# Will this change to a Trainium2 kernel pass its check?

The kernel runs 3 model parts in a row (gptneo, yuan, nllbd) on the 8 cores of one Trainium2 chip. It is written with Tile and Bass and kept as a source tree under src/, which a build step joins into one file. The check builds it, runs it in the instruction-level simulator with the race detector on, and compares the outputs with a reference. The source before the change passes.

## The change

~~~diff
--- a/src/common/layout.py
+++ b/src/common/layout.py
@@ -38,7 +38,7 @@
     "w_up3": (96 * K, 8 * K, "part", "mlp"),
     "w_down3": (104 * K, 8 * K, "part", "mlp"),
     **{f"w_att3_{i}": (136 * K + 2 * K * i, 2 * K, "values", "cross") for i in range(6)},
-    "mem": (112 * K, 6 * K, "sum1", "memory"),
+    "mem": (112 * K, 6 * K, "values", "memory"),
     "mem_t": (118 * K, 6 * K, "memory", "ln2"),
     "kc_t": (124 * K, 768, "cross", "cross"),
     "vc": (124 * K + 768, 768, "cross", "crossmix"),
@@ -109,8 +109,8 @@
     "y0": (0, 1, "sum0", "sum0"),
     "h_t0": (0, 1, "qkv", "qkv"),
     "h_t1": (1, 1, "qkv", "qkv"),
-    "qk": (2, 1, "qkv", "qkv"),
-    "v": (3, 1, "qkv", "qkv"),
+    "qk": (2, 1, "qkv", "rope"),
+    "v": (3, 1, "qkv", "keys2"),
     "q_t": (0, 1, "rope", "rope"),
     "s_t": (0, 1, "keys2", "probs"),
     "s": (1, 1, "probs", "probs"),
--- a/src/nllbd/weights.py
+++ b/src/nllbd/weights.py
@@ -19,15 +19,15 @@
     env.stream.group(k.rows3, [(k.rows3[:, i, :], row(n)) for i, n in enumerate(("b_o", "b_co", "b_down"))], sync)
 def first(env):
     env.w_att = [env.sbuf(f"w_att3_{i}", [P, KT, P]) for i in range(len(ATT))]
+    env.mem = env.sbuf("mem", [P, RT, D])
     _attention(env, "w_q", "w_k", "w_v")
+    env.stream.load(env.mem, env.ins["nllbd_mem"][:, :].rearrange("(r p) d -> p r d", p=P))
 def second(env, arrived):
     env.stream.hold(arrived)
-    env.mem = env.sbuf("mem", [P, RT, D])
-    env.stream.load(env.mem, env.ins["nllbd_mem"][:, :].rearrange("(r p) d -> p r d", p=P))
     env.w_o3 = _full(env, "w_o", "w_o3")
-    _attention(env, "w_ck", "w_cv", "w_cq")
 def third(env, arrived):
     env.stream.hold(arrived)
+    _attention(env, "w_ck", "w_cv", "w_cq")
     env.w_co3 = _full(env, "w_co", "w_co3")
     env.w_up3 = env.sbuf("w_up3", [P, KT, HID])
     env.stream.load(env.w_up3, _rows(env, "w_up"))
--- a/src/schedule.py
+++ b/src/schedule.py
@@ -35,14 +35,17 @@
             vals.load(c)
         warm(env, k, "warm_qkv", 12)
         q = qkv.project(env, k, y0)
+        qkv.scale(env, k, q)
         cache.turn(5)
         qkv.turn(env, k, q)
+        for c in (6, 7):
+            cache.turn(c)
+        qkv.operand(env, k, q)
         outproj.own_columns(env, y0)
         probs.prepare(env, k)
         outproj.loads(env)
         for c in (6, 7):
             vals.load(c)
-            cache.turn(c)
         env.stream.store(env.outs[0][:, :], y0[:].rearrange("p r f -> p (r f)"))
         s_t = scores.begin(env)
         for c in range(8):
@@ -55,14 +58,14 @@
         mix = vals.run(p)
         sent0 = outproj.partial(env, xch, mix, 0)
         part1 = outproj.partial_sums(env, mix, 1)
-        warm(env, k, "warm_part", 12)
+        warm(env, k, "warm_part", 11)
         y1 = outproj.total(env, k, xch, sent0, 0)
         sent1 = outproj.send(xch, part1, 1)
         nllbd_weights.second(env, y1)
-        warm(env, k, "warm_ln1", 22)
+        warm(env, k, "warm_ln1", 26)
         res, heads = selfattn.run(env, k, xch, y1)
         mem = memory.turn(env, k)
-        warm(env, k, "warm_mix", 6)
+        warm(env, k, "warm_mix", 7)
         nllbd_weights.third(env, heads)
         selfattn.finish(env, k, res, heads)
         memory.keys_values(env, k, mem)
--- a/src/yuan/qkv.py
+++ b/src/yuan/qkv.py
@@ -26,41 +26,41 @@
     out = Query()
     out.qk, out.v_acc, out.rstd, out.rstd_q = qk, v, rstd, rstd_q
     return out
+def scale(env, k, out):
+    out.s = env.sbuf("qk_s", [P, 4, 2, 64], F32)
+    flat = out.s[:].rearrange("p h c e -> p (h c e)")
+    for at, rstd in ((0, out.rstd_q), (256, out.rstd)):
+        env.nc.scalar.activation(out=flat[:, at : at + 256], in_=out.qk[:, at : at + 256], func=ACT.Copy, scale=rstd)
 def turn(env, k, out):
-    nc, qk, v, rstd, rstd_q = env.nc, out.qk, out.v_acc, out.rstd, out.rstd_q
-    s = env.sbuf("qk_s", [P, 4, 2, 64], F32)
-    s_flat = s[:].rearrange("p h c e -> p (h c e)")
-    nc.scalar.activation(out=s_flat[:, 0:256], in_=qk[:, 0:256], func=ACT.Copy, scale=rstd_q)
-    nc.scalar.activation(out=s_flat[:, 256:512], in_=qk[:, 256:512], func=ACT.Copy, scale=rstd)
-    out.v = env.sbuf("v_new", [P, HEADS, P], F32)
-    nc.vector.tensor_scalar(
-        out=out.v[:].rearrange("p h e -> p (h e)"), in0=v[:], scalar1=rstd, scalar2=None, op0=ALU.mult
-    )
-    rot = _turn(env, k, s)
-    q = env.sbuf("q_bf", [P, HEADS, P])
-    nc.vector.tensor_copy(out=q[:], in_=rot[:, 0:2, :])
-    turned = env.psum("q_t", [P, HEADS, P], BF16)
-    for head in range(HEADS):
-        nc.tensor.transpose(turned[:, head, :], q[:, head, :], k.ident[:])
-    out.q_t = env.sbuf("q_t", [P, HEADS, P])
-    nc.vector.tensor_copy(out=out.q_t[:], in_=turned[:])
-    out.s_new = k.stat[:, 32:34]
-    dots = env.sbuf("dot_junk", [P, P], F32)
-    for head in range(HEADS):
-        nc.vector.tensor_tensor_reduce(
-            out=dots[:], in0=rot[:, head, :], in1=rot[:, 2 + head, :], scale=1.0, scalar=0.0, op0=ALU.mult, op1=ALU.add,
-            accum_out=k.stat[:, 32 + head : 33 + head],
-        )
-def _turn(env, k, s):
     nc = env.nc
     cos, sin = env.sbuf("qk_cos", [P, 4, 2, 64], F32), env.sbuf("qk_sin", [P, 4, 2, 64], F32)
     for i, t in enumerate((cos, sin)):
         trig = k.trig[:, i, :].unsqueeze(1).to_broadcast([P, 8, 64])
         nc.vector.tensor_tensor(
-            out=t[:].rearrange("p h c e -> p (h c) e"), in0=s[:].rearrange("p h c e -> p (h c) e"), in1=trig, op=ALU.mult
+            out=t[:].rearrange("p h c e -> p (h c) e"), in0=out.s[:].rearrange("p h c e -> p (h c) e"), in1=trig,
+            op=ALU.mult,
         )
-    rot = env.sbuf("qk_rot", [P, 4, P], F32)
-    nc.vector.tensor_tensor(out=rot[:, :, 0:64], in0=cos[:, :, 0, :], in1=sin[:, :, 1, :], op=ALU.subtract)
-    nc.vector.tensor_tensor(out=rot[:, :, 64:128], in0=cos[:, :, 1, :], in1=sin[:, :, 0, :], op=ALU.add)
-    return rot
+    out.rot = env.sbuf("qk_rot", [P, 4, P], F32)
+    nc.vector.tensor_tensor(out=out.rot[:, :, 0:64], in0=cos[:, :, 0, :], in1=sin[:, :, 1, :], op=ALU.subtract)
+    nc.vector.tensor_tensor(out=out.rot[:, :, 64:128], in0=cos[:, :, 1, :], in1=sin[:, :, 0, :], op=ALU.add)
+    out.q = env.sbuf("q_bf", [P, HEADS, P])
+    nc.vector.tensor_copy(out=out.q[:], in_=out.rot[:, 0:2, :])
+def operand(env, k, out):
+    nc = env.nc
+    turned = env.psum("q_t", [P, HEADS, P], BF16)
+    for head in range(HEADS):
+        nc.tensor.transpose(turned[:, head, :], out.q[:, head, :], k.ident[:])
+    out.q_t = env.sbuf("q_t", [P, HEADS, P])
+    nc.vector.tensor_copy(out=out.q_t[:], in_=turned[:])
+    out.v = env.sbuf("v_new", [P, HEADS, P], F32)
+    nc.vector.tensor_scalar(
+        out=out.v[:].rearrange("p h e -> p (h e)"), in0=out.v_acc[:], scalar1=out.rstd, scalar2=None, op0=ALU.mult
+    )
+    out.s_new = k.stat[:, 32:34]
+    dots = env.sbuf("dot_junk", [P, P], F32)
+    for head in range(HEADS):
+        nc.vector.tensor_tensor_reduce(
+            out=dots[:], in0=out.rot[:, head, :], in1=out.rot[:, 2 + head, :], scale=1.0, scalar=0.0, op0=ALU.mult,
+            op1=ALU.add, accum_out=k.stat[:, 32 + head : 33 + head],
+        )
 
~~~

## Review

The diff moves the SBUF phase of mem, the PSUM phases of qk and v, the weight loads and the split of qkv.turn. How does src/common/layout.py define places and phases, and which entries overlap mem?

~~~text
$ cat -n src/common/layout.py | sed -n '1,80p'
1	K = 1024
2	STAGES = (
3	    "load", "norm", "up", "down", "keys0", "sum0", "keys1", "qkv", "rope", "keys2", "probs", "values", "part", "sum1",
4	    "ln1", "self", "selfmix", "memory", "ln2", "cross", "crossmix", "ln3", "mlp", "final",
5	)
6	BUFFERS = {
7	    **{f"g_up{i}": (8 * K * i, 8 * K, "load", "up") for i in range(4)},
8	    **{f"g_down{i}": (32 * K + 8 * K * i, 8 * K, "load", "down") for i in range(4)},
9	    "x0": (104 * K, 2 * K, "load", "norm"),
10	    "x1": (106 * K, 2 * K, "load", "norm"),
11	    "xn": (108 * K, 4 * K, "norm", "norm"),
12	    "h": (112 * K, 4 * K, "norm", "up"),
13	    "hid": (116 * K, 2 * K, "up", "down"),
14	    "part": (118 * K, 4 * K, "down", "sum0"),
15	    **{f"w_{n}": (128 * K + 8 * K * i, 8 * K, "load", "qkv") for i, n in enumerate("qkv")},
16	    "y0_t": (112 * K, 4 * K, "qkv", "qkv"),
17	    "sq_junk": (116 * K, 4 * K, "qkv", "qkv"),
18	    "qk_s": (116 * K, 2 * K, "rope", "rope"),
19	    "qk_cos": (118 * K, 2 * K, "rope", "rope"),
20	    "qk_sin": (120 * K, 2 * K, "rope", "rope"),
21	    "qk_rot": (122 * K, 2 * K, "rope", "rope"),
22	    **{f"k_raw{i}": (152 * K + 8 * K * i, 8 * K, "load", "keys0") for i in range(3)},
23	    **{f"k_raw{i}": (56 * K - 8 * K * (i - 3), 8 * K, "keys0", "keys1") for i in (3, 4)},
24	    **{f"k_raw{i}": (152 * K + 8 * K * (i - 5), 8 * K, "sum0", "keys2") for i in (5, 6, 7)},
25	    **{f"k_t{i}": (64 * K + 8 * K * i, 8 * K, "keys0" if i < 5 else "keys1" if i < 6 else "keys2", "keys2") for i in range(8)},
26	    "s_t": (112 * K, 1 * K, "probs", "probs"),
27	    "p": (113 * K, 1 * K, "probs", "probs"),
28	    "spread": (148 * K, 4 * K, "rope", "probs"),
29	    "p_blk": (118 * K, 4 * K, "probs", "values"),
30	    "zeros": (205 * K + 512, 1 * K, "load", "final"),
31	    **{f"v_raw{i}": (8 * K * i, 8 * K, "qkv", "values") for i in range(8)},
32	    "w_o": (128 * K, 8 * K, "keys2", "sum1"),
33	    "mix_t": (125 * K + 512, 512, "values", "part"),
34	    "yo_part0": (32 * K, 2 * K, "part", "sum1"),
35	    "yo_part1": (34 * K, 2 * K, "part", "sum1"),
36	    "w_o3": (64 * K, 16 * K, "part", "selfmix"),
37	    "w_co3": (80 * K, 16 * K, "part", "crossmix"),
38	    "w_up3": (96 * K, 8 * K, "part", "mlp"),
39	    "w_down3": (104 * K, 8 * K, "part", "mlp"),
40	    **{f"w_att3_{i}": (136 * K + 2 * K * i, 2 * K, "values", "cross") for i in range(6)},
41	    "mem": (112 * K, 6 * K, "sum1", "memory"),
42	    "mem_t": (118 * K, 6 * K, "memory", "ln2"),
43	    "kc_t": (124 * K, 768, "cross", "cross"),
44	    "vc": (124 * K + 768, 768, "cross", "crossmix"),
45	    "rows3": (152 * K, 6 * K, "probs", "final"),
46	    "xn3": (0, 2 * K, "self", "mlp"),
47	    "h3": (2 * K, 2 * K, "self", "mlp"),
48	    "q3_t": (4 * K, 256, "self", "cross"),
49	    "k3_t": (4 * K + 256, 256, "self", "self"),
50	    "v3": (4 * K + 512, 256, "self", "selfmix"),
51	    "mix3": (4 * K + 768, 256, "selfmix", "crossmix"),
52	    "p3": (5 * K, 3 * K, "self", "crossmix"),
53	    "pn3": (8 * K, 1536, "self", "crossmix"),
54	    "pt3": (10 * K, 1536, "selfmix", "crossmix"),
55	    "hid3": (12 * K, 1 * K, "mlp", "mlp"),
56	    "part3": (13 * K, 2 * K, "mlp", "final"),
57	    "blk3": (15 * K, 256, "final", "final"),
58	    "res_b": (16 * K, 2 * K, "mlp", "mlp"),
59	    "x_blk": (203 * K, 512, "load", "sum0"),
60	    "y0_blk": (203 * K + 512, 512, "sum0", "qkv"),
61	    "y0_own": (203 * K, 512, "qkv", "crossmix"),
62	    "y1_blk0": (204 * K, 256, "sum1", "sum1"),
63	    "y1_blk1": (204 * K + 256, 256, "sum1", "crossmix"),
64	    "v_new": (206 * K + 512, 1 * K, "qkv", "probs"),
65	    "q_bf": (124 * K, 512, "rope", "rope"),
66	    "q_t": (204 * K + 512, 512, "qkv", "keys2"),
67	    "pv_new": (122 * K, 512, "probs", "values"),
68	    "dot_junk": (124 * K + 512, 512, "rope", "rope"),
69	    "stat": (205 * K, 256, "load", "final"),
70	    "rx_gptneo_parts": (176 * K, 4 * K, "load", "final"),
71	    "rx_gptneo_y": (180 * K, 4 * K, "load", "final"),
72	    "rx_yuan_parts0": (184 * K, 2 * K, "load", "final"),
73	    "rx_yuan_y0": (186 * K, 2 * K, "load", "final"),
74	    "rx_yuan_parts1": (188 * K, 2 * K, "load", "final"),
75	    "rx_yuan_y1": (190 * K, 2 * K, "load", "final"),
76	    "rx_nllbd_self": (192 * K, 2 * K, "load", "final"),
77	    "rx_nllbd_cross": (194 * K, 2 * K, "load", "final"),
78	    "rx_nllbd_parts": (196 * K, 2 * K, "load", "final"),
79	    "rx_nllbd_y": (198 * K, 2 * K, "load", "final"),
80	    "ident": (200 * K, 256, "load", "final"),
~~~

BUFFERS in src/common/layout.py gives a fixed place and a first and last stage to each SBUF tensor: k_t6 starts at 112 K and k_t7 at 120 K, 8 K each, beside qk_rot at 122 K and q_bf at 124 K. The change now turns chunks 6 and 7 before operand reads those two. The same table shows mem at 112 K for 6 K, which the change advances from stage sum1 to stage values, beside s_t at 112 K and p at 113 K. Which lines in src/ create tensors from the table or refer to BUFFERS and STAGES?

~~~text
$ grep -rnE 'BUFFERS|STAGES|def sbuf|def psum|BANKS|tile_pool|release|layout' src
src/common/arena.py:1:from src.common.layout import BANKS, BUFFERS, STAGES
src/common/arena.py:5:    order = {s: i for i, s in enumerate(STAGES)}
src/common/arena.py:6:    rows = [("sbuf", n, *r) for n, r in BUFFERS.items()] + [("psum", n, *r) for n, r in BANKS.items()]
src/common/arena.py:18:    def sbuf(self, name, shape, dtype):
src/common/arena.py:19:        at, size = BUFFERS[name][:2]
src/common/arena.py:25:    def psum(self, name, shape, dtype):
src/common/arena.py:26:        bank = BANKS[name][0]
src/common/layout.py:2:STAGES = (
src/common/layout.py:6:BUFFERS = {
src/common/layout.py:99:BANKS = {
src/common/env.py:22:    def sbuf(self, name, shape, dtype=BF16):
src/common/env.py:24:    def psum(self, name, shape, dtype=F32):
src/common/exchange.py:2:BUFFERS = {
src/common/exchange.py:20:        self.rx = {n: self.env.sbuf("rx_" + n, s, BF16) for n, s in BUFFERS.items()}
~~~

The grep showed src/common/arena.py reading both tables. Hazards so far: k_t7 over qk_rot and q_bf, mem over s_t and p. How does src/common/arena.py place tensors, and does it check anything beyond the table?

~~~text
$ cat -n src/common/arena.py | sed -n '1,60p'
1	from src.common.layout import BANKS, BUFFERS, STAGES
2	BANK = 2048
3	SIZE = {"float32": 4, "bfloat16": 2}
4	def check():
5	    order = {s: i for i, s in enumerate(STAGES)}
6	    rows = [("sbuf", n, *r) for n, r in BUFFERS.items()] + [("psum", n, *r) for n, r in BANKS.items()]
7	    for i, (kind, name, at, size, first, last) in enumerate(rows):
8	        assert order[first] <= order[last], name
9	        for kind2, name2, at2, size2, first2, last2 in rows[:i]:
10	            bytes_meet = kind == kind2 and at < at2 + size2 and at2 < at + size
11	            lives_meet = order[first] <= order[last2] and order[first2] <= order[last]
12	            assert not (bytes_meet and lives_meet), f"{name} and {name2} share {kind} bytes while both live"
13	class Arena:
14	    def __init__(self, tc, stack):
15	        check()
16	        self._sbuf = stack.enter_context(tc.sbuf_pool(name="arena", bufs=1))
17	        self._psum = stack.enter_context(tc.psum_pool(name="banks", bufs=1))
18	    def sbuf(self, name, shape, dtype):
19	        at, size = BUFFERS[name][:2]
20	        need = SIZE[dtype.name] if hasattr(dtype, "name") else 4
21	        for n in shape[1:]:
22	            need *= n
23	        assert need <= size, f"{name} needs {need} bytes, the plan has {size}"
24	        return self._sbuf.tile(list(shape), dtype, name=name, tag=name, offset=at)
25	    def psum(self, name, shape, dtype):
26	        bank = BANKS[name][0]
27	        return self._psum.tile(list(shape), dtype, name=name, tag=name, offset=bank * BANK)
~~~

The table lookup is in arena.py, and the diff touches src/schedule.py around lines 35 and 55. In what order does the unchanged schedule issue chunk turns, value loads, the projection, probabilities, memory and weight loads?

~~~text
$ cat -n src/schedule.py | sed -n '1,80p'
1	from src.common import consts, exchange
2	from src.common.warm import prepare, warm
3	from src.gptneo import combine, down, prologue, up
4	from src.nllbd import cross, final, memory, mlp, selfattn
5	from src.nllbd import weights as nllbd_weights
6	from src.yuan import keys, outproj, probs, qkv, scores, values
7	def run(env):
8	    with env.tc.manual_schedule(), exchange.Exchange(env) as xch:
9	        k = consts.loads(env)
10	        cache = keys.Keys(env, k)
11	        vals = values.Values(env, k)
12	        prologue.loads(env)
13	        for c in range(3):
14	            cache.load(c)
15	        qkv.loads(env)
16	        consts.own_columns(env, k)
17	        consts.build(env, k)
18	        prepare(env, k)
19	        h = prologue.norm(env, k)
20	        k.vecs1.finish(k)
21	        consts.trig(env, k)
22	        hid = up.run(env, k, h)
23	        part = down.run(env, hid)
24	        for c in (3, 4):
25	            cache.load(c)
26	        parts = combine.send(env, xch, part)
27	        for c in range(3):
28	            cache.turn(c)
29	        for c in (5, 6, 7):
30	            cache.load(c)
31	        y0 = combine.total(env, k, xch, parts)
32	        for c in (3, 4):
33	            cache.turn(c)
34	        for c in range(6):
35	            vals.load(c)
36	        warm(env, k, "warm_qkv", 12)
37	        q = qkv.project(env, k, y0)
38	        cache.turn(5)
39	        qkv.turn(env, k, q)
40	        outproj.own_columns(env, y0)
41	        probs.prepare(env, k)
42	        outproj.loads(env)
43	        for c in (6, 7):
44	            vals.load(c)
45	            cache.turn(c)
46	        env.stream.store(env.outs[0][:, :], y0[:].rearrange("p r f -> p (r f)"))
47	        s_t = scores.begin(env)
48	        for c in range(8):
49	            scores.chunk(env, q, cache, s_t, c)
50	        nllbd_weights.small(env, k)
51	        p = probs.run(env, k, q, s_t)
52	        k.gains3.finish()
53	        k.vecs3.finish(k)
54	        nllbd_weights.first(env)
55	        mix = vals.run(p)
56	        sent0 = outproj.partial(env, xch, mix, 0)
57	        part1 = outproj.partial_sums(env, mix, 1)
58	        warm(env, k, "warm_part", 12)
59	        y1 = outproj.total(env, k, xch, sent0, 0)
60	        sent1 = outproj.send(xch, part1, 1)
61	        nllbd_weights.second(env, y1)
62	        warm(env, k, "warm_ln1", 22)
63	        res, heads = selfattn.run(env, k, xch, y1)
64	        mem = memory.turn(env, k)
65	        warm(env, k, "warm_mix", 6)
66	        nllbd_weights.third(env, heads)
67	        selfattn.finish(env, k, res, heads)
68	        memory.keys_values(env, k, mem)
69	        heads = cross.run(env, k, xch, res, mem)
70	        y1b = outproj.total(env, k, xch, sent1, 1)
71	        for i, y in enumerate((y1, y1b)):
72	            env.stream.store(env.outs[1][:, i * 1024 : (i + 1) * 1024], y[:].rearrange("p r f -> p (r f)"))
73	        warm(env, k, "warm_csoft", 12)
74	        cross.finish(env, k, res, heads)
75	        warm(env, k, "warm_ln3", 9)
76	        part = mlp.run(env, k, res)
77	        warm(env, k, "warm_last", 13)
78	        final.run(env, k, xch, part)
~~~

The old schedule ran qkv.turn whole before the turns of chunks 6 and 7 and the loads of values 6 and 7. Where does src/yuan/keys.py allocate k_raw, k_t and their PSUM bank, and which engines read and write them?

~~~text
$ cat -n src/yuan/keys.py | sed -n '1,50p'
1	from src.common.env import BF16, P
2	from src.common.stream import SHORT
3	from src.common.turn import copy
4	from src.yuan.config import CHUNK, CHUNKS, E, G, SUB, U
5	ENGINES = (0, 1, 0, 0, 1, 0, 1, 0)
6	def groups_of(cache):
7	    return cache[:, :, :, :].rearrange("b k s e -> (b k s e)").rearrange("(i p x) -> p i x", p=P, x=U * E)
8	class Keys:
9	    def __init__(self, env, k):
10	        self.env, self.k = env, k
11	        self.src = groups_of(env.ins["yuan_k_past"])
12	        self.raw, self.k_t = {}, []
13	    def load(self, c):
14	        raw = self.raw[c] = self.env.sbuf(f"k_raw{c}", [P, CHUNK, U, E])
15	        flat = raw[:].rearrange("p i u e -> p i (u e)")
16	        self.env.stream.loads(raw, [(flat[:, i, :], self.src[:, c * CHUNK + i, :]) for i in range(CHUNK)], SHORT)
17	    def turn(self, c):
18	        nc, raw = self.env.nc, self.raw[c]
19	        self.k_t.append(self.env.sbuf(f"k_t{c}", [P, CHUNK, G, P]))
20	        for i in range(CHUNK):
21	            turn = c * CHUNK + i
22	            bank = self.env.psum(f"k_t{turn % 4}", [P, G, U, SUB], BF16)
23	            for u in range(U):
24	                nc.tensor.transpose(bank[:, :, u, :], raw[:, i, u, :], self.k.ident[:])
25	            copy(self.env, ENGINES[turn % 8], self.k_t[c][:, i, :, :], bank[:].rearrange("p g u s -> p g (u s)"))
~~~

Keys.turn allocates k_t6 and k_t7 before its copies; in the new order operand still reads q_bf and rot. Arena.sbuf passes an offset and a tag to tile() of a pool with bufs=1, so overlap between tags depends on the library. Which docs lines state what happens when tiles with an explicit offset overlap, and how a later read of the older tile is treated?

~~~text
$ grep -rnE 'offset|[Oo]verlap|[Rr]elease|[Dd]eadlock' docs
(library or docs, not printed)
~~~

docs/SKILL.md line 167 names offset=N and line 169 points to 02-tile.md on waits. Which lines of 02-tile.md state the rule for placed tiles, released slots and program order?

~~~text
$ grep -rnE 'offset=|released|[Dd]eadlock|placed tile' docs/trainium-docs/programming-models/02-tile.md
(library or docs, not printed)
~~~

The grep pointed to 02-tile.md lines 48 to 65 and 206: the first write of a tile placed with offset= is held until the last use of tiles written earlier on its bytes, and under manual_schedule the compile stops if an instruction waits for a pool slot that nothing but a later instruction of its own engine would free. Keys.turn picks the engine of each copy by ENGINES[turn % 8] with CHUNK turns per chunk. Line 25 of src/yuan/keys.py passes an engine index to copy, imported from src/common/turn.py. Which engine does index 0 name, and which index 1?

~~~text
$ cat -n src/common/turn.py | sed -n '1,40p'
1	from src.common.env import ACT, ALU, BF16, P
2	def turn_columns(env, k, out, x, banks, gain=None, bias=None):
3	    nc = env.nc
4	    n = out.shape[1]
5	    half = n // 2
6	    cols = x.rearrange("t (p j) -> t j p", j=n)
7	    for b, name in enumerate(banks):
8	        bank = env.psum(name, [P, half, P], BF16)
9	        for j in range(half):
10	            nc.tensor.transpose(bank[:, j, :], cols[:, b * half + j, :], k.ident[:])
11	        for j in range(half):
12	            kt = b * half + j
13	            one = None if gain is None else gain[:, kt : kt + 1]
14	            two = None if bias is None else bias[:, kt : kt + 1]
15	            scale_shift(env, b, out[:, kt, :], bank[:, j, :], one, two)
16	def scale_shift(env, turn, out, in_, gain, bias):
17	    nc = env.nc
18	    if turn % 2:
19	        nc.scalar.activation(
20	            out=out, in_=in_, func=ACT.Identity, scale=1.0 if gain is None else gain, bias=0.0 if bias is None else bias
21	        )
22	    elif bias is None:
23	        nc.vector.tensor_scalar(out=out, in0=in_, scalar1=gain, scalar2=None, op0=ALU.mult)
24	    elif gain is None:
25	        nc.vector.tensor_scalar(out=out, in0=in_, scalar1=bias, scalar2=None, op0=ALU.add)
26	    else:
27	        nc.vector.tensor_scalar(out=out, in0=in_, scalar1=gain, scalar2=bias, op0=ALU.mult, op1=ALU.add)
28	def copy(env, turn, out, in_):
29	    if turn % 2:
30	        env.nc.scalar.copy(out=out, in_=in_)
31	    else:
32	        env.nc.vector.tensor_copy(out=out, in_=in_)
~~~

copy(0) is vector and copy(1) scalar. Remaining sizes: what are CHUNK, G, SEQS and HEADS in src/yuan/config.py, so that the turn that meets qk_rot's bytes is known?

~~~text
$ cat -n src/yuan/config.py | sed -n '1,30p'
1	ALL = ("core_a", "core_b", "hbm")
2	SHARDS = {
3	    "yuan_w_q": (None, ALL),
4	    "yuan_w_k": (None, ALL),
5	    "yuan_w_v": (None, ALL),
6	    "yuan_w_o": (ALL, None),
7	    "yuan_k_past": (None, ALL, None, None),
8	    "yuan_v_past": (None, ALL, None, None),
9	}
10	D, HEADS, E, S, B = 2048, 2, 128, 128, 128
11	KT = D // 128
12	EPS = 1e-6
13	SCALE = 0.088388348
14	SEQS = 4
15	G, U, SUB = SEQS * HEADS, SEQS * HEADS, 128 // (SEQS * HEADS)
16	GROUPS = B // SEQS
17	CHUNK = 4
18	CHUNKS = GROUPS // CHUNK
~~~

CHUNK is 4, so chunk 7 (turns 28 to 31) takes ENGINES 1, 0, 1, 0. The other open hazard is the early mem load over s_t and p. The mem tile at 112 K would now be written before vals.run, beside s_t at 112 K and p at 113 K, which BUFFERS closes at probs. In src/yuan/probs.py, what are the last uses of these two tiles?

~~~text
$ cat -n src/yuan/probs.py | sed -n '1,65p'
1	from src.common.env import ACT, ALU, AXIS, F32, P
2	from src.common.softmax import exp_row, minus_max
3	from src.common.turn import copy
4	from src.yuan.config import GROUPS, HEADS, SEQS, SUB, U
5	class Probs:
6	    pass
7	def prepare(env, k):
8	    nc = env.nc
9	    k.spread = env.sbuf("spread", [P, HEADS, U, SEQS, HEADS, SUB])
10	    nc.gpsimd.memset(k.spread[:].rearrange("p k u a h s -> p (k u a h s)"), 0.0)
11	    k.place = env.sbuf("place", [P, SEQS], F32)
12	    nc.vector.tensor_reduce(
13	        out=k.place[:], in_=k.ident_f[:].rearrange("p (i a) -> p a i", a=SEQS), axis=AXIS.X, op=ALU.add
14	    )
15	def run(env, k, q, s_t):
16	    nc, stat = env.nc, k.stat
17	    turned = env.sbuf("s_t", [P, HEADS, P], F32)
18	    nc.vector.tensor_copy(out=turned[:], in_=s_t[:])
19	    s = env.psum("s", [P, HEADS, P])
20	    for head in range(HEADS):
21	        nc.tensor.transpose(s[:, head, :], turned[:, head, :], k.ident_f[:])
22	    shift, total, new, inv = stat[:, 34:36], stat[:, 36:38], stat[:, 38:40], stat[:, 40:42]
23	    minus_max(env, shift, s[:], q.s_new)
24	    p = env.sbuf("p", [P, HEADS, P], F32)
25	    for head in range(HEADS):
26	        exp_row(env, p[:, head, :], s[:, head, :], shift[:, head : head + 1], total[:, head : head + 1])
27	    nc.vector.tensor_tensor(out=new, in0=q.s_new, in1=shift, op=ALU.add)
28	    nc.scalar.activation(out=new, in_=new, func=ACT.Exp)
29	    nc.vector.tensor_tensor(out=total, in0=total, in1=new, op=ALU.add)
30	    nc.vector.reciprocal(out=inv, in_=total)
31	    nc.vector.tensor_tensor(out=new, in0=new, in1=inv, op=ALU.mult)
32	    placed = stat[:, 42:50].rearrange("p (h a) -> p h a", h=HEADS)
33	    for head in range(HEADS):
34	        nc.vector.tensor_scalar(
35	            out=placed[:, head, :], in0=k.place[:], scalar1=inv[:, head : head + 1], scalar2=None, op0=ALU.mult
36	        )
37	    for head in range(HEADS):
38	        nc.vector.tensor_tensor(
39	            out=k.spread[:, head, :, :, head, :],
40	            in0=p[:, head, :].rearrange("p (u s) -> p u s", u=U).unsqueeze(2).to_broadcast([P, U, SEQS, SUB]),
41	            in1=placed[:, head, :].unsqueeze(1).unsqueeze(3).to_broadcast([P, U, SEQS, SUB]),
42	            op=ALU.mult,
43	        )
44	    out = Probs()
45	    out.pv = env.sbuf("pv_new", [P, HEADS, P])
46	    for head in range(HEADS):
47	        nc.scalar.activation(
48	            out=out.pv[:, head, :], in_=q.v[:, head, :], func=ACT.Copy, scale=new[:, head : head + 1]
49	        )
50	    out.blk = env.sbuf("p_blk", [P, U, GROUPS, SEQS * HEADS])
51	    for b in range(U // 2):
52	        bank = env.psum(f"p_t{b}", [P, 2, HEADS, P])
53	        for u in range(2):
54	            for head in range(HEADS):
55	                nc.tensor.matmul(
56	                    bank[:, u, head, :], k.spread[:, head, 2 * b + u, :, :, :].rearrange("p a h s -> p (a h s)"),
57	                    k.ident[:], start=True, stop=True,
58	                )
59	        copy(
60	            env, b, out.blk[:, 2 * b : 2 * b + 2, :, :].rearrange("p u i (a h) -> p u (i a) h", h=HEADS),
61	            bank[:].rearrange("p u h b -> p u b h"),
62	        )
63	    return out
~~~

probs.run shows vector as last reader of p through spread, ahead of the mem load. The deciding lines are those of k_t7 against qk_rot: does the changed kernel stop on that cycle of waits?

## Verdict

1. Altered: chunks 6 and 7 are turned between qkv.turn and the new operand; mem loads at another point.
2. Before: qkv.turn had used qk_rot, q_bf and dot_junk for the last time before cache.turn(7), so k_t7's wait on its bytes could be met.
3. Now: k_t7 is 120 K to 128 K; qk_rot is 122 K to 124 K. Each turn writes G*128*2 = 8*256 = 2 K, so turn 29 (7*4 + 1) writes qk_rot's bytes; ENGINES[29 % 8 = 5] is 0, vector. Tile makes that write wait for qk_rot's last use, the dot products in operand, which stand later on vector. That closes a cycle.
4. arena.check compares declared stages, and the table still says rope for these tiles, so it likely accepts.
5. k_t6 (112 K to 120 K) meets qk_s and qk_cos, last used in turn: closed.
6. mem meets s_t and p, read in probs.run before first: closed.

Forecast: deadlock.

## The check

~~~text
tile_stack_gptneo_yuan_nllbd.py: 33 modules, 1143 lines
E   concourse.bass_interp.DeadlockException: Deadlock detected!
E   Tile k_t7_987 (needed by I-997, InstTensorCopy from src/common/turn.py:30) is waiting for a slot of tag 'k_t7' (without tag= or offset=, a tile's tag is its name) of pool 'arena' (bufs=1); live tiles on the bytes of that tag's free slots: qk_rot_941.
E   If tiles on the same bytes must be live at the same time, give one of them other bytes, for example with offset= or a larger ring window.
Core 0 deadlocked waiting for tile slot k_t7_987 (space=SB, bytes=1048576, tag=Some("k_t7_arena_95")) in I-997
Core 0 deadlocked waiting for tile slot k_t7_987 (space=SB, bytes=1048576, tag=Some("k_t7_arena_95")) in I-1007
(cores stuck: [0]; every core's waits and its program are in check.log)
1 failed
~~~

## Finding the cause

The check confirmed the deadlock: k_t7 waits for its slot while qk_rot is live, first at I-997, on scalar by turn.py line 30, so at turn 28, one turn sooner than the forecast's turn 29. What does check.log say about I-1007, and which instructions stand blocked behind it?

~~~text
$ grep -rnE 'I-1007|I-997|qk_rot|q_bf|dot_junk' check.log
2:Core 0, ins I-1017, InstTensorCopy from src/common/turn.py:30 deadlocked waiting for instruction I-997, InstTensorCopy from src/common/turn.py:30 to start in instruction I-1017
3:Core 0, ins I-1027, InstTensorCopy from src/common/turn.py:32 deadlocked waiting for instruction I-1007, InstTensorCopy from src/common/turn.py:32 to start in instruction I-1027
6:Core 0, ins I-1036, InstCustomDveAnt from src/yuan/qkv.py:62 deadlocked waiting for instruction I-997, InstTensorCopy from src/common/turn.py:30 to start in instruction I-1036
25210:Core 0, ins I-1288, InstMatmult from src/yuan/scores.py:9 deadlocked waiting for instruction I-997, InstTensorCopy from src/common/turn.py:30 to complete in instruction I-1288
25436:Core 0, ins I-1289, InstMatmult from src/yuan/scores.py:9 deadlocked waiting for instruction I-997, InstTensorCopy from src/common/turn.py:30 to complete in instruction I-1289
25663:Core 0, ins I-1290, InstMatmult from src/yuan/scores.py:9 deadlocked waiting for instruction I-997, InstTensorCopy from src/common/turn.py:30 to complete in instruction I-1290
25891:Core 0, ins I-1291, InstMatmult from src/yuan/scores.py:9 deadlocked waiting for instruction I-997, InstTensorCopy from src/common/turn.py:30 to complete in instruction I-1291
26120:Core 0, ins I-1292, InstMatmult from src/yuan/scores.py:9 deadlocked waiting for instruction I-997, InstTensorCopy from src/common/turn.py:30 to complete in instruction I-1292
26350:Core 0, ins I-1293, InstMatmult from src/yuan/scores.py:9 deadlocked waiting for instruction I-997, InstTensorCopy from src/common/turn.py:30 to complete in instruction I-1293
26581:Core 0, ins I-1294, InstMatmult from src/yuan/scores.py:9 deadlocked waiting for instruction I-997, InstTensorCopy from src/common/turn.py:30 to complete in instruction I-1294
26813:Core 0, ins I-1295, InstMatmult from src/yuan/scores.py:9 deadlocked waiting for instruction I-997, InstTensorCopy from src/common/turn.py:30 to complete in instruction I-1295
27047:Core 0, ins I-1296, InstMatmult from src/yuan/scores.py:9 deadlocked waiting for instruction I-1007, InstTensorCopy from src/common/turn.py:32 to complete in instruction I-1296
27281:Core 0, ins I-1297, InstMatmult from src/yuan/scores.py:9 deadlocked waiting for instruction I-1007, InstTensorCopy from src/common/turn.py:32 to complete in instruction I-1297
27516:Core 0, ins I-1298, InstMatmult from src/yuan/scores.py:9 deadlocked waiting for instruction I-1007, InstTensorCopy from src/common/turn.py:32 to complete in instruction I-1298
27752:Core 0, ins I-1299, InstMatmult from src/yuan/scores.py:9 deadlocked waiting for instruction I-1007, InstTensorCopy from src/common/turn.py:32 to complete in instruction I-1299
27989:Core 0, ins I-1300, InstMatmult from src/yuan/scores.py:9 deadlocked waiting for instruction I-1007, InstTensorCopy from src/common/turn.py:32 to complete in instruction I-1300
[cut]
~~~

The message asks for other bytes for one of the tiles. The change put qk_rot and q_bf across the turn of chunk 7, live from rope to keys2, and dot_junk after that turn, in keys2; the three take 3 K. Which entries of the tables start between 128 K and 152 K, and in which stages?

~~~text
$ grep -rnE '\((12[89]|13[0-9]|14[0-9]|15[01]) \* K' src/common/layout.py
15:    **{f"w_{n}": (128 * K + 8 * K * i, 8 * K, "load", "qkv") for i, n in enumerate("qkv")},
28:    "spread": (148 * K, 4 * K, "rope", "probs"),
32:    "w_o": (128 * K, 8 * K, "keys2", "sum1"),
40:    **{f"w_att3_{i}": (136 * K + 2 * K * i, 2 * K, "values", "cross") for i in range(6)},
~~~

The tiles of the rotation could also be used outside qkv.py. Which lines in src/ name qk_rot, q_bf, dot_junk, qk_s, qk_cos or qk_sin, so that the last use of each is known for a new place?

~~~text
$ grep -rnE 'qk_rot|q_bf|dot_junk|qk_s\b|qk_cos|qk_sin|out\.rot|out\.q\b' src
src/common/layout.py:18:    "qk_s": (116 * K, 2 * K, "rope", "rope"),
src/common/layout.py:19:    "qk_cos": (118 * K, 2 * K, "rope", "rope"),
src/common/layout.py:20:    "qk_sin": (120 * K, 2 * K, "rope", "rope"),
src/common/layout.py:21:    "qk_rot": (122 * K, 2 * K, "rope", "rope"),
src/common/layout.py:65:    "q_bf": (124 * K, 512, "rope", "rope"),
src/common/layout.py:68:    "dot_junk": (124 * K + 512, 512, "rope", "rope"),
src/yuan/qkv.py:30:    out.s = env.sbuf("qk_s", [P, 4, 2, 64], F32)
src/yuan/qkv.py:36:    cos, sin = env.sbuf("qk_cos", [P, 4, 2, 64], F32), env.sbuf("qk_sin", [P, 4, 2, 64], F32)
src/yuan/qkv.py:43:    out.rot = env.sbuf("qk_rot", [P, 4, P], F32)
src/yuan/qkv.py:44:    nc.vector.tensor_tensor(out=out.rot[:, :, 0:64], in0=cos[:, :, 0, :], in1=sin[:, :, 1, :], op=ALU.subtract)
src/yuan/qkv.py:45:    nc.vector.tensor_tensor(out=out.rot[:, :, 64:128], in0=cos[:, :, 1, :], in1=sin[:, :, 0, :], op=ALU.add)
src/yuan/qkv.py:46:    out.q = env.sbuf("q_bf", [P, HEADS, P])
src/yuan/qkv.py:47:    nc.vector.tensor_copy(out=out.q[:], in_=out.rot[:, 0:2, :])
src/yuan/qkv.py:52:        nc.tensor.transpose(turned[:, head, :], out.q[:, head, :], k.ident[:])
src/yuan/qkv.py:60:    dots = env.sbuf("dot_junk", [P, P], F32)
src/yuan/qkv.py:63:            out=dots[:], in0=out.rot[:, head, :], in1=out.rot[:, 2 + head, :], scale=1.0, scalar=0.0, op0=ALU.mult,
~~~

Lines 15, 28, 32 and 40 of layout.py are what the pattern found from 128 K to 152 K: w_k ends at qkv, w_o stops at 136 K, spread starts at 148 K, w_att3 starts at values. The tiles' users were found in qkv.py alone. Do the three tiles at 136 K to 139 K break the cycle?

The message names k_t7, which needs its slot at I-997 (scalar copy, turn.py line 30) while qk_rot is live on the same bytes. The message also shows I-1007 waiting for that slot; the check.log lines give I-1007 as a vector copy (turn.py line 32) and show I-1036, the dot product at qkv.py line 62, waiting for I-997. k_t7 covers 120 K to 128 K; qk_rot, q_bf and dot_junk cover 122 K to 125 K. The change moved the turn of chunk 7 ahead of qkv.operand, which holds the last uses of qk_rot and q_bf and writes dot_junk. So the copies wait for the dot products, and these stand behind them. The layout kept rope as the only stage of the three tiles, so arena.check saw no overlap with keys2.

~~~diff
--- a/src/common/layout.py
+++ b/src/common/layout.py
@@ -18,7 +18,7 @@
     "qk_s": (116 * K, 2 * K, "rope", "rope"),
     "qk_cos": (118 * K, 2 * K, "rope", "rope"),
     "qk_sin": (120 * K, 2 * K, "rope", "rope"),
-    "qk_rot": (122 * K, 2 * K, "rope", "rope"),
+    "qk_rot": (136 * K, 2 * K, "rope", "keys2"),
     **{f"k_raw{i}": (152 * K + 8 * K * i, 8 * K, "load", "keys0") for i in range(3)},
     **{f"k_raw{i}": (56 * K - 8 * K * (i - 3), 8 * K, "keys0", "keys1") for i in (3, 4)},
     **{f"k_raw{i}": (152 * K + 8 * K * (i - 5), 8 * K, "sum0", "keys2") for i in (5, 6, 7)},
@@ -62,10 +62,10 @@
     "y1_blk0": (204 * K, 256, "sum1", "sum1"),
     "y1_blk1": (204 * K + 256, 256, "sum1", "crossmix"),
     "v_new": (206 * K + 512, 1 * K, "qkv", "probs"),
-    "q_bf": (124 * K, 512, "rope", "rope"),
+    "q_bf": (138 * K, 512, "rope", "keys2"),
     "q_t": (204 * K + 512, 512, "qkv", "keys2"),
     "pv_new": (122 * K, 512, "probs", "values"),
-    "dot_junk": (124 * K + 512, 512, "rope", "rope"),
+    "dot_junk": (138 * K + 512, 512, "keys2", "keys2"),
     "stat": (205 * K, 256, "load", "final"),
     "rx_gptneo_parts": (176 * K, 4 * K, "load", "final"),
     "rx_gptneo_y": (180 * K, 4 * K, "load", "final"),
~~~

The kernel should build and pass: qk_rot, q_bf and dot_junk lie between the end of w_o at 136 K and spread at 148 K, after w_k's last matmul and before w_att3_0 and w_att3_1 load, so k_t7 waits for qk_sin, whose last use stands ahead of it.

~~~text
tile_stack_gptneo_yuan_nllbd.py: 33 modules, 1143 lines
Relative error of output 0 in the simulator: 2.730e-03
Relative error of output 1 in the simulator: 4.047e-03
Relative error of output 2 in the simulator: 6.748e-03
1 passed
~~~

The fix was run again with one part left out at a time (lines of the changed kernel):
- src/common/layout.py:21: needed; without it: E   concourse.bass_interp.DeadlockException: Deadlock detected!
- src/common/layout.py:65: not needed, the check passes without it.
- src/common/layout.py:68: not needed, the check passes without it.

What is left of the fix, which passes:

~~~diff
--- a/src/common/layout.py
+++ b/src/common/layout.py
@@ -18,7 +18,7 @@
     "qk_s": (116 * K, 2 * K, "rope", "rope"),
     "qk_cos": (118 * K, 2 * K, "rope", "rope"),
     "qk_sin": (120 * K, 2 * K, "rope", "rope"),
-    "qk_rot": (122 * K, 2 * K, "rope", "rope"),
+    "qk_rot": (136 * K, 2 * K, "rope", "keys2"),
     **{f"k_raw{i}": (152 * K + 8 * K * i, 8 * K, "load", "keys0") for i in range(3)},
     **{f"k_raw{i}": (56 * K - 8 * K * (i - 3), 8 * K, "keys0", "keys1") for i in (3, 4)},
     **{f"k_raw{i}": (152 * K + 8 * K * (i - 5), 8 * K, "sum0", "keys2") for i in (5, 6, 7)},
~~~

## Why

The change runs cache.turn(7) before qkv.operand, while src/common/layout.py kept qk_rot at 122 K, inside k_t7 (120 K to 128 K). The copies into k_t7, I-997 on scalar and I-1007 on vector, waited for its slot while qk_rot was live; qk_rot's dot products in operand stood behind I-1007 on vector. The build stopped with "Deadlock detected!". Moving qk_rot alone to 136 K passed, and the run without that move, with q_bf and dot_junk moved, deadlocked, so the runs isolate qk_rot's place; none varied the order on vector alone.

In these runs, qk_rot on k_t7's bytes failed with vector's copy into k_t7 ahead of the dot products, and the check passed with the dot products ahead of that copy or with qk_rot on bytes outside k_t7.

Read before the verdict: src/common/layout.py:1-80, src/common/arena.py:1-60, src/schedule.py:1-80, src/yuan/keys.py:1-50, src/common/turn.py:1-40, src/yuan/config.py:1-30, src/yuan/probs.py:1-65.
